# Will this change to a Trainium2 kernel pass its check?

The kernel runs 3 model parts in a row (beit, dsv2, gptneo) on the 8 cores of one Trainium2 chip. It is written with Tile and Bass and kept as a source tree under src/, which a build step joins into one file. The check builds it, runs it in the instruction-level simulator with the race detector on, and compares the outputs with a reference. The source before the change passes.

## The change

~~~diff
--- a/src/beit/stages.py
+++ b/src/beit/stages.py
@@ -60,12 +60,12 @@
         scatter(cc, 0, t.mixr[:], t.mixT[:], "R p (S c) -> S p R c")
         own_rows(k)
         vectors(k)
-        dsv2.tables(k)
-        dsv2.diagonals(k)
+        dsv2.fold_query(k)
         done = {}
         with tc.tile_critical(name="beit_out", done=done):
             nc.sync.wait_ge(s.pe, 1)
-            k.load(done, "beit.wdn", "dsv2.lift")
+            k.load(done, "beit.wdn", "dsv2.wg2")
+            warm(nc, arena, c, 6, 8)
             at = out_proj.project(nc, arena, c, t, s)
             warm(nc, arena, c, 6, 8)
             at = out_proj.norm(nc, arena, c, t, s, at)
@@ -75,14 +75,14 @@
                                  c.cols_a, c.eps6, *[arena.banks[i] for i in (0, 2, 3, 4, 5, 6, 7)]])
         for p, (dst, src) in enumerate(zip(mlp.landing(t), (t.hs0, t.hs1, t.hs2, t.hs3))):
             gather(cc, (1, 2, 13, 14)[p], flat(dst), src[:].rearrange("p k c -> p (k c)"), hold=p == 3)
+        dsv2.tables(k)
         dsv2.fold_own(k)
-        dsv2.fold_query(k)
         gather(cc, 12, k.d.wkv[:], k.d.wkvs[:])
         done = {}
         with tc.tile_critical(name="beit_mlp", done=done):
             nc.sync.wait_ge(s.pe, 1)
             k.load(done, "dsv2.wg0", "dsv2.wg0")
-            warm(nc, arena, c, 6, 3)
+            warm(nc, arena, c, 6, 6)
             at = mlp.up(nc, arena, c, t, s)
             done[(s.pe, at[0])] = [t.wup[:], *[x[:] for x in mlp.landing(t)]]
             at = mlp.down(nc, arena, t, s, at)
--- a/src/common/order.py
+++ b/src/common/order.py
@@ -2,10 +2,10 @@
     "beit.x0", "beit.x1", "beit.x2", "beit.x3", "beit.wq", "beit.wk", "beit.wv", "beit.hank0", "beit.hank1",
     "dsv2.wqr", "beit.wo", "beit.wup",
     "beit.bor", "beit.lsr", "dsv2.cos", "dsv2.sin", "dsv2.grow",
-    "beit.wdn", "dsv2.lift",
+    "beit.wdn", "dsv2.lift", "dsv2.wg2",
     "dsv2.wg0",
-    "gptneo.k0", "gptneo.k1", "dsv2.wo", "dsv2.wu0",
-    "dsv2.wg2", "dsv2.wu2", "dsv2.wg1", "dsv2.wu1", "dsv2.sg1", "dsv2.su1", "dsv2.wd0", "dsv2.wd1", "dsv2.wd2", "dsv2.wd3",
+    "gptneo.k0", "gptneo.k1", "dsv2.wo", "dsv2.wu0", "dsv2.wu2",
+    "dsv2.wg1", "dsv2.wu1", "dsv2.sg1", "dsv2.su1", "dsv2.wd0", "dsv2.wd1", "dsv2.wd2", "dsv2.wd3",
     "gptneo.wq", "gptneo.wk", "gptneo.wv", "gptneo.v0", "gptneo.v1", "gptneo.wo",
 )
 NUMBER = {name: n for n, name in enumerate(ORDER)}
--- a/src/dsv2/plan.py
+++ b/src/dsv2/plan.py
@@ -10,8 +10,8 @@
     "dsv2.wg": ("gate", 0, [128, 16, 880], BF16),
     "dsv2.wu": ("up", 0, [128, 16, 880], BF16),
     "dsv2.wd": ("down", 0, [128, 7, 2048], BF16),
-    "dsv2.diag": ("act", 2048, [128, 16, 128], BF16),
-    "dsv2.down": ("act", 6144, [128, 2, 128], BF16),
+    "dsv2.half": ("act", 2048, [128, 3, 384], F32),
+    "dsv2.halfo": ("act", 2048, [128, 576], F32),
     "dsv2.gown": ("const", 9984, [128, 2], F32),
     "dsv2.qtab": ("const", 3200, [128, 384], F32),
     "dsv2.cs": ("const", 4736, [128, 3, 128], BF16),
--- a/src/dsv2/stages.py
+++ b/src/dsv2/stages.py
@@ -16,6 +16,7 @@
         with tc.tile_critical(name="dsv2_entry", done=done):
             nc.sync.wait_ge(s.pe, 3)
             k.load(done, "gptneo.k0", "dsv2.wu0")
+            warm(nc, arena, c, 4, 8)
             at = latents.norm(nc, arena, c, t, s)
             query.piece(nc, arena, t, 0)
             query.piece(nc, arena, t, 1)
@@ -26,7 +27,7 @@
             done[(s.dve, at[2])] = [arena.banks[3][:]]
             at = query.last_piece(nc, arena, t, s, at)
             settle(done, s, at, [t.wqc, t.latn, t.ktmp, t.krot, t.kcs, t.small, t.hT, t.rall, t.rq, t.qn, t.qr, t.qtab,
-                                 c.eye, c.ones32, c.cols_b, c.eps6, *[arena.banks[i] for i in (1, 2, 4, 7)]])
+                                 c.eye, c.ones, c.ones32, c.cols_b, c.eps6, *[arena.banks[i] for i in (1, 2, 4, 7)]])
         gather(cc, 2, beit.flat(t.lat), t.lsrc[:].rearrange("p k c -> p (k c)"))
         beit.rows(k)
         done = {}
--- a/src/dsv2/start.py
+++ b/src/dsv2/start.py
@@ -3,23 +3,19 @@
 def fold_own(k):
     s, t, done = k.s, k.d, {}
     with k.tc.tile_critical(name="dsv2_fold", done=done):
-        at = weights.fold_own(k.nc, k.arena, k.c, t, s, k.on_dve, (0, 0, 0, 0))
-        settle(done, s, at, [t.gown, t.down, t.wkvo, t.wkvs, k.c.eye, k.c.cols_b, k.arena.banks[3], k.arena.banks[7]])
-def diagonals(k):
-    s, t, done = k.s, k.d, {}
-    with k.tc.tile_critical(name="dsv2_diag", done=done):
-        at = weights.diagonals(k.nc, k.c, t, s)
-        settle(done, s, at, [t.diag, k.c.eye, k.c.cols_b])
+        at = weights.fold_own(k.nc, k.c, t, s, k.on_dve)
+        settle(done, s, at, [t.gown, t.halfo, t.wkvo, t.wkvs, k.c.cols_b])
 def fold_query(k):
     s, t, done = k.s, k.d, {}
     with k.tc.tile_critical(name="dsv2_fold_q", done=done):
-        at = weights.fold_query(k.nc, k.arena, k.c, t, s)
-        settle(done, s, at, [t.diag, t.wqr, t.wqc, *[k.arena.banks[i] for i in (0, 1, 2, 6)]])
+        at = weights.fold_query(k.nc, k.c, t, s)
+        settle(done, s, at, [t.half, t.wqr, t.wqc, k.c.cols_b])
 def tables(k):
     s, t, done = k.s, k.d, {}
     with k.tc.tile_critical(name="dsv2_tables", done=done):
         at = weights.tables(k.nc, k.arena, k.c, t, s, config.SCALE, k.on_dve)
-        settle(done, s, at, [t.cs, t.cst, t.kcs, t.tab, t.town, t.grow, t.gates, t.qtab, k.c.eye, k.c.ones, k.arena.banks[1], k.arena.banks[7]])
+        settle(done, s, at, [t.cs, t.cst, t.kcs, t.tab, t.town, t.grow, t.gates, t.qtab, k.c.eye, k.c.ones,
+                             *[k.arena.banks[i] for i in (1, 6, 7)]])
 def landing(k):
     return [k.d.hT[:, p, :, :, :] for p in range(4)]
 
--- a/src/dsv2/weights.py
+++ b/src/dsv2/weights.py
@@ -2,58 +2,49 @@
 from concourse import mybir
 from src.common.consts import first_column
 from src.common.order import NUMBER
-from src.common.pe import accumulate, empty, turn
+from src.common.pe import turn
+from src.common.warm import warm
 from src.common.sems import RING
 ALU = mybir.AluOpType
 ACT = mybir.ActivationFunctionType
-def diagonals(nc, c, t, s):
+def fold_query(nc, c, t, s):
     g = first_column("dsv2_g_a")
-    for j in range(16):
-        d = nc.scalar.activation(t.diag[:, j, :], c.eye[:], ACT.Copy, scale=c.cols_b[:, g + j:g + j + 1])
-    d.then_inc(s.act, 1)
-    return 0, 1, 0, 0
-def fold_query(nc, arena, c, t, s):
     load = NUMBER["dsv2.wqr"]
-    nc.tensor.wait_ge(s.ring[load % RING], 16 * (load // RING + 1))
+    for engine in (nc.scalar, nc.vector):
+        engine.wait_ge(s.ring[load % RING], 16 * (load // RING + 1))
     for k in range(8):
-        out = arena.bank((0, 2, 1, 6)[k % 4], 384)
-        if k >= 4:
-            nc.tensor.wait_ge((s.act, s.dve)[k % 2], k // 2 - 1)
-        nc.tensor.matmul(out, t.diag[:, k, :], t.wqr[:, k, :], start=True, stop=False)
-        nc.tensor.matmul(out, t.diag[:, 8 + k, :], t.wqr[:, 8 + k, :], start=False, stop=True).then_inc(s.pe, 1)
-        (nc.scalar, nc.vector)[k % 2].wait_ge(s.pe, k + 1)
-        empty(nc, s, k % 2 == 0, t.wqc[:, k, :].rearrange("p (h c) -> p h c", h=2)[:, :, 0:192], out.rearrange("p (h c) -> p h c", h=2))
+        half = t.half[:, k % 3, :]
+        if k >= 3:
+            nc.scalar.wait_ge(s.dve, k - 2)
+        nc.scalar.activation(half, t.wqr[:, k, :], ACT.Copy, scale=c.cols_b[:, g + k:g + k + 1]).then_inc(s.act, 1)
+        nc.vector.wait_ge(s.act, k + 1)
+        nc.vector.scalar_tensor_tensor(t.wqc[:, k, :].rearrange("p (h c) -> p h c", h=2)[:, :, 0:192],
+                                       t.wqr[:, 8 + k, :].rearrange("p (h c) -> p h c", h=2), c.cols_b[:, g + 8 + k:g + 9 + k],
+                                       half.rearrange("p (h c) -> p h c", h=2), ALU.mult, ALU.add).then_inc(s.dve, 1)
     w = t.wqc[:, :, :].rearrange("p k (h c) -> p k h c", h=2)
-    nc.vector.wait_ge(s.act, 4)
-    nc.vector.wait_ge(s.dve, 4)
+    nc.vector.wait_ge(s.dve, 8)
     nc.vector.tensor_copy(w[:, :, :, 192:224], w[:, :, :, 160:192])
     nc.vector.tensor_copy(w[:, :, :, 224:256], w[:, :, :, 128:160]).then_inc(s.dve, 1)
-    return 8, 4, 5, 0
-def fold_own(nc, arena, c, t, s, pid, at):
-    pe, act, dve, pool = at
+    return 0, 8, 9, 0
+def fold_own(nc, c, t, s, pid):
     g = first_column("dsv2_g_a")
     gains = c.cols_b[:, g:g + 16].rearrange("p (n k) -> p n k", n=2)
     nc.vector.tensor_copy(t.gown[:].unsqueeze(2), gains[:, :, bass.ds(pid, 1)]).then_inc(s.dve, 1)
-    nc.vector.wait_ge(s.dve, dve + 1)
-    for n in range(2):
-        last = nc.vector.tensor_scalar(t.down[:, n, :], c.eye[:], t.gown[:, n:n + 1], None, ALU.mult)
-    last.then_inc(s.dve, 1)
-    nc.tensor.wait_ge(s.own, 32)
-    nc.tensor.wait_ge(s.dve, dve + 2)
-    for bank, cols in ((7, slice(0, 512)), (3, slice(512, 576))):
-        out = arena.bank(bank, cols.stop - cols.start)
-        accumulate(nc, out, ((t.down[:, n, :], t.wkvo[:, n, cols]) for n in range(2))).then_inc(s.pe, 1)
-    nc.scalar.wait_ge(s.pe, pe + 1)
-    empty(nc, s, True, t.wkvs[:, 0:512], arena.bank(7))
-    nc.vector.wait_ge(s.pe, pe + 2)
-    empty(nc, s, False, t.wkvs[:, 512:576], arena.bank(3, 64))
-    return pe + 2, act + 1, dve + 3, pool
+    for engine in (nc.scalar, nc.vector):
+        engine.wait_ge(s.own, 32)
+    nc.scalar.wait_ge(s.dve, 1)
+    nc.scalar.activation(t.halfo[:], t.wkvo[:, 0, :], ACT.Copy, scale=t.gown[:, 0:1]).then_inc(s.act, 1)
+    nc.vector.wait_ge(s.dve, 1)
+    nc.vector.wait_ge(s.act, 1)
+    nc.vector.scalar_tensor_tensor(t.wkvs[:], t.wkvo[:, 1, :], t.gown[:, 1:2], t.halfo[:], ALU.mult, ALU.add).then_inc(s.dve, 1)
+    return 0, 1, 2, 0
 def tables(nc, arena, c, t, s, scale, pid):
     for name, engine in (("grow", nc.tensor), ("cos", nc.vector), ("sin", nc.vector)):
         load = NUMBER["dsv2." + name]
         engine.wait_ge(s.ring[load % RING], 16 * (load // RING + 1))
     gates = arena.bank(1, 384)
     nc.tensor.matmul(gates, c.ones[0:1, :], t.grow[:], start=True, stop=True).then_inc(s.pe, 1)
+    warm(nc, arena, c, 6, 3)
     cos, sin = (t.cst[:, n, :].rearrange("p (i c) -> p i c", i=3) for n in range(2))
     nc.vector.tensor_copy(t.cs[:, :, 0:64].rearrange("p i (d c) -> p i d c", d=2), cos.unsqueeze(2).broadcast_to([128, 3, 2, 32]))
     nc.vector.tensor_copy(t.cs[:, :, 96:128], sin)
@@ -62,6 +53,7 @@
     out = arena.bank16(7)
     nc.tensor.wait_ge(s.dve, 1)
     turn(nc, out, (t.cs[:, i, :] for i in range(3)), c.eye).then_inc(s.pe, 1)
+    warm(nc, arena, c, 6, 8)
     nc.vector.wait_ge(s.pe, 1)
     nc.vector.tensor_copy(t.gates[:, 0, :], gates)
     nc.vector.tensor_copy(t.gates[0:64, 1, :], gates[0:64, :])
~~~

## Review

The diff moves dsv2.fold_query and dsv2.tables, moves dsv2.wg2 in ORDER and adds it to the load of beit_out, and adds warm products. The question here is how src/beit/stages.py orders its critical sections, loads and gathers around the moved calls.

~~~text
$ cat -n src/beit/stages.py | sed -n '1,80p'
1	from src.beit import attention as mix
2	from src.beit import finish, loads, mlp, norm_in, out_proj, qkv
3	from src.common import consts, stream
4	from src.common.exchange import EVERY, gather, scatter
5	from src.common.sems import settle
6	from src.common.warm import warm
7	from src.dsv2 import loads as dsv2_loads
8	from src.dsv2 import start as dsv2
9	def flat(x):
10	    return x[:].rearrange("p r k c -> p r (k c)")
11	def start(k):
12	    nc, c, s, t, d = k.nc, k.c, k.s, k.b, k.d
13	    nc.scalar.preload_act_table_set("natural_log_exp_and_others")
14	    done = {}
15	    with k.tc.tile_critical(name="loads_in", done=done):
16	        k.load(done, "beit.x0", "beit.hank1")
17	        k.on_sp = nc.sync.partition_id()
18	    with k.tc.tile_critical(name="pid_dve", done={(s.dve, 1): []}):
19	        k.on_dve = nc.vector.partition_id()
20	        nc.vector.nop().then_inc(s.dve, 1)
21	    consts.build(nc, c)
22	    done = {}
23	    with k.tc.tile_critical(name="own", done=done):
24	        out_proj.choose(nc, c, t, s, k.on_dve)
25	        done[(s.dve, 2)] = [t.sel[:], c.eye[:]]
26	        k.pid = nc.gpsimd.partition_id()
27	        nc.gpsimd.nop().then_inc(s.pool, 1)
28	        done[(s.pool, 1)] = []
29	def vectors(k):
30	    arena, c, s, t, done = k.arena, k.c, k.s, k.b, {}
31	    with k.tc.tile_critical(name="beit_vec", done=done):
32	        at = out_proj.vectors(k.nc, arena, c, t, s)
33	        settle(done, s, at, [t.lsa, t.lsr, t.bls, c.cols_a, c.ones, arena.banks[3]])
34	def own_rows(k):
35	    t, done = k.b, {}
36	    with k.tc.tile_critical(name="beit_own", done=done):
37	        out_proj.own_rows(k.nc, k.arena, t).then_inc(k.s.pe, 1)
38	        done[(k.s.pe, 1)] = [t.sel[:], t.x[:], k.arena.banks[5][:]]
39	def attention(k):
40	    nc, tc, arena, c, s, t = k.nc, k.tc, k.arena, k.c, k.s, k.b
41	    done = {}
42	    with tc.tile_critical(name="beit_in", done=done):
43	        nc.sync.wait_ge(s.pe, 1)
44	        sp = k.load(done, "dsv2.wqr", "dsv2.wqr")
45	        sp = stream.own(nc, s, done, dsv2_loads.own_tiles(k.d, k.ins, k.on_sp), k.d.wkvo, sp)
46	        k.load(done, "beit.wo", "dsv2.grow", sp)
47	        warm(nc, arena, c, 5, 12)
48	        consts.load_first(nc, c, s, k.ins)
49	        consts.load_columns(nc, c, s, k.ins)
50	        at = norm_in.run(nc, arena, c, t, s)
51	        done.update({(s.dve, at[2] + 1): [c.cols_a[:]], (s.dve, at[2] + 3): [c.cols_b[:]]})
52	        at = qkv.run(nc, arena, c, t, s, at)
53	        at = mix.run(nc, arena, c, t, s, at)
54	        settle(done, s, at, [t.x, t.h, t.hT, t.stats, t.aggr, t.small, t.wq, t.wk, t.wv, t.qT, t.kT, t.v, t.p, t.pt, t.mixT, t.hank,
55	                             t.gb, c.eye, c.flip, c.ones, c.first, c.rows_a, c.rows_b, c.eps6, *arena.banks])
56	def feed_forward(k):
57	    nc, tc, arena, c, s, t = k.nc, k.tc, k.arena, k.c, k.s, k.b
58	    land = [t.mixr, *mlp.landing(t), t.yall0, t.yall1, t.yall2, t.yall3, k.d.hT, k.d.rall, k.d.wkv]
59	    with tc.collective(replica_groups=EVERY, shared_outs=[x[:] for x in land], sems=15) as cc:
60	        scatter(cc, 0, t.mixr[:], t.mixT[:], "R p (S c) -> S p R c")
61	        own_rows(k)
62	        vectors(k)
63	        dsv2.tables(k)
64	        dsv2.diagonals(k)
65	        done = {}
66	        with tc.tile_critical(name="beit_out", done=done):
67	            nc.sync.wait_ge(s.pe, 1)
68	            k.load(done, "beit.wdn", "dsv2.lift")
69	            at = out_proj.project(nc, arena, c, t, s)
70	            warm(nc, arena, c, 6, 8)
71	            at = out_proj.norm(nc, arena, c, t, s, at)
72	            done.update({(s.act, at[1] - 1): [t.hs0[:]], (s.dve, at[2] - 1): [t.hs1[:]], (s.act, at[1]): [t.hs2[:]], (s.dve, at[2]): [t.hs3[:]]})
73	            at = out_proj.turn_residual(nc, arena, c, t, s, at)
74	            settle(done, s, at, [t.mixr, t.wo, t.lsa, t.bor, t.x1, t.stats, t.aggr, t.small, t.hn, t.x1bT, t.bls, c.eye, c.eye32, c.halves, c.ones,
75	                                 c.cols_a, c.eps6, *[arena.banks[i] for i in (0, 2, 3, 4, 5, 6, 7)]])
76	        for p, (dst, src) in enumerate(zip(mlp.landing(t), (t.hs0, t.hs1, t.hs2, t.hs3))):
77	            gather(cc, (1, 2, 13, 14)[p], flat(dst), src[:].rearrange("p k c -> p (k c)"), hold=p == 3)
78	        dsv2.fold_own(k)
79	        dsv2.fold_query(k)
80	        gather(cc, 12, k.d.wkv[:], k.d.wkvs[:])
~~~

The lines show tables and diagonals ahead of beit_out at lines 63-64, fold_own and fold_query after the gathers at 78-79, and wkv gathered at 80. The question here is where src/dsv2/plan.py places gate, act and the other dsv2 tiles.

~~~text
$ cat -n src/dsv2/plan.py | sed -n '1,80p'
1	from src.common.arena import BF16, F32
2	TABLE = {
3	    "dsv2.wqr": ("raw", 0, [128, 16, 384], BF16),
4	    "dsv2.wkv": ("raw", 12288, [128, 8, 576], BF16),
5	    "dsv2.wkvo": ("raw", 21504, [128, 2, 576], BF16),
6	    "dsv2.wkvs": ("raw", 23808, [128, 576], BF16),
7	    "dsv2.wqc": ("attn", 0, [128, 8, 512], BF16),
8	    "dsv2.lift": ("attn", 17408, [128, 4, 512], BF16),
9	    "dsv2.wo": ("attn", 21504, [128, 16, 256], BF16),
10	    "dsv2.wg": ("gate", 0, [128, 16, 880], BF16),
11	    "dsv2.wu": ("up", 0, [128, 16, 880], BF16),
12	    "dsv2.wd": ("down", 0, [128, 7, 2048], BF16),
13	    "dsv2.diag": ("act", 2048, [128, 16, 128], BF16),
14	    "dsv2.down": ("act", 6144, [128, 2, 128], BF16),
15	    "dsv2.gown": ("const", 9984, [128, 2], F32),
16	    "dsv2.qtab": ("const", 3200, [128, 384], F32),
17	    "dsv2.cs": ("const", 4736, [128, 3, 128], BF16),
18	    "dsv2.kcs": ("const", 5504, [64, 128], BF16),
19	    "dsv2.cst": ("const", 7296, [128, 2, 96], BF16),
20	    "dsv2.tab": ("const", 7680, [128, 384], BF16),
21	    "dsv2.town": ("const", 8448, [128, 64], BF16),
22	    "dsv2.grow": ("const", 8960, [1, 384], BF16),
23	    "dsv2.gates": ("const", 5760, [128, 2, 384], BF16),
24	    "dsv2.lsrc": ("const", 7296, [128, 5, 64], BF16),
25	    "dsv2.latn": ("const", 7936, [64, 512], BF16),
26	    "dsv2.krot": ("const", 8960, [64, 2, 64], BF16),
27	    "dsv2.ktmp": ("const", 9216, [64, 2, 64], F32),
28	    "dsv2.small": ("const", 9728, [128, 64], F32),
29	    "dsv2.hT": ("attn", 8192, [128, 4, 8, 2, 64], BF16),
30	    "dsv2.rall": ("act", 0, [1, 8, 64], F32),
31	    "dsv2.rq": ("act", 2048, [128, 384], F32),
32	    "dsv2.lat": ("early", 8192, [128, 8, 5, 64], BF16),
33	    "dsv2.mix0": ("early", 13312, [128, 8, 384], BF16),
34	    "dsv2.mix1": ("early", 19456, [128, 8, 384], BF16),
35	    "dsv2.resid": ("early", 25600, [128, 6, 2, 64], BF16),
36	    "dsv2.qn": ("early", 27648, [128, 2, 384], BF16),
37	    "dsv2.qr": ("early", 29184, [128, 2, 384], BF16),
38	    "dsv2.kn": ("early", 30720, [128, 2, 384], BF16),
39	    "dsv2.v": ("early", 32256, [128, 3, 256], BF16),
40	    "dsv2.pt": ("early", 33792, [128, 2, 3, 384], BF16),
41	    "dsv2.p": ("early", 38400, [128, 3, 384], BF16),
42	    "dsv2.latv": ("act", 2048, [128, 4, 384], BF16),
43	    "dsv2.mixs0": ("act", 5120, [128, 384], BF16),
44	    "dsv2.mixs1": ("act", 5888, [128, 384], BF16),
45	    "dsv2.x2T": ("raw", 24576, [128, 2, 384], F32),
46	    "dsv2.residg": ("act", 6656, [128, 2, 384], BF16),
47	    "dsv2.xgs0": ("early", 35328, [128, 192], BF16),
48	    "dsv2.xgs1": ("early", 35712, [128, 192], BF16),
49	    "dsv2.xgs2": ("early", 36096, [128, 384], BF16),
50	    "dsv2.sq": ("early", 36864, [128, 2, 384], BF16),
51	    "dsv2.ssrow": ("early", 38400, [1, 384], F32),
52	    "dsv2.x2n": ("act", 5376, [128, 3, 256], F32),
53	    "dsv2.xg0": ("early", 0, [128, 8, 384], BF16),
54	    "dsv2.xg1": ("early", 6144, [128, 8, 384], BF16),
55	    "dsv2.ssall": ("early", 40960, [8, 384], F32),
56	    "dsv2.rst": ("early", 27648, [128, 384], F32),
57	    "dsv2.rstg": ("early", 29184, [128, 2, 384], F32),
58	    "dsv2.t1": ("early", 32256, [128, 2, 384], F32),
59	    "dsv2.t2": ("early", 35328, [128, 2, 384], F32),
60	    "dsv2.sil": ("early", 38400, [128, 2, 384], BF16),
61	    "dsv2.hid": ("act", 0, [128, 7, 384], BF16),
62	    "dsv2.ysrc0": ("early", 13312, [128, 2048], BF16),
63	    "dsv2.ysrc1": ("early", 17408, [128, 2048], BF16),
64	    "dsv2.ysrc2": ("early", 21504, [128, 2048], BF16),
65	    "dsv2.yall0": ("gate", 0, [128, 8, 256], BF16),
66	    "dsv2.yall1": ("gate", 4096, [128, 8, 256], BF16),
67	    "dsv2.y16all": ("gate", 12288, [128, 8, 256], BF16),
68	    "dsv2.y1all0": ("up", 0, [128, 8, 256], BF16),
69	    "dsv2.y1all1": ("up", 4096, [128, 8, 256], BF16),
70	    "dsv2.y1all2": ("up", 8192, [128, 8, 256], BF16),
71	    "dsv2.four": ("up", 12288, [128, 4, 256], F32),
72	    "dsv2.y16s": ("gate", 22016, [128, 16, 16], BF16),
73	    "dsv2.y1n0": ("gate", 25088, [128, 256], BF16),
74	    "dsv2.y1n1": ("gate", 25600, [128, 256], BF16),
75	    "dsv2.y1n2": ("gate", 26112, [128, 256], BF16),
76	}
~~~

The same plan file decides the slots of half and halfo. The question here is which places in the whole of src/ name the regions act, gate and up.

~~~text
$ grep -rnE '"(act|gate|up)"' src
src/gptneo/norm.py:27:    nc.scalar.wait_ge(*h.mark("act", nc.scalar.activation(t.rst[:], arena.bank(6, 16), ACT.Ln, bias=c.eps5[:], scale=1.0 / 2048)))
src/gptneo/norm.py:28:    return h.mark("act", nc.scalar.activation(t.rst[:], t.rst[:], ACT.Exp, scale=-0.5))
src/gptneo/plan.py:9:    "gptneo.oall": ("gate", 16384, [128, 8, 256], BF16),
src/gptneo/plan.py:10:    "gptneo.xT": ("up", 20480, [128, 16, 16], BF16),
src/gptneo/plan.py:11:    "gptneo.cen": ("up", 20992, [128, 16, 16], F32),
src/gptneo/plan.py:12:    "gptneo.sq": ("up", 22016, [128, 16, 16], BF16),
src/gptneo/plan.py:13:    "gptneo.hg": ("up", 23040, [128, 16, 17], BF16),
src/gptneo/plan.py:14:    "gptneo.rst": ("up", 23584, [128, 16], F32),
src/gptneo/plan.py:15:    "gptneo.qf": ("up", 23808, [128, 32], F32),
src/gptneo/plan.py:16:    "gptneo.qb": ("up", 23936, [128, 32], BF16),
src/gptneo/plan.py:17:    "gptneo.vn": ("up", 24000, [128, 32], F32),
src/gptneo/plan.py:18:    "gptneo.prod": ("up", 24128, [128, 32], F32),
src/gptneo/plan.py:19:    "gptneo.sT": ("up", 24256, [128, 32], F32),
src/gptneo/plan.py:20:    "gptneo.pT": ("up", 24384, [128, 32], BF16),
src/gptneo/plan.py:21:    "gptneo.mix": ("up", 24448, [128, 32], BF16),
src/gptneo/plan.py:22:    "gptneo.small": ("up", 24512, [32, 16], F32),
src/gptneo/plan.py:23:    "gptneo.diag": ("up", 24576, [32, 32], F32),
src/gptneo/plan.py:24:    "gptneo.p": ("up", 24704, [32, 128], BF16),
src/gptneo/plan.py:25:    "gptneo.os": ("up", 24960, [128, 16, 16], BF16),
src/gptneo/plan.py:26:    "gptneo.xb": ("up", 25472, [128, 16, 16], F32),
src/gptneo/plan.py:27:    "gptneo.o": ("up", 26496, [128, 2, 128], BF16),
src/gptneo/plan.py:28:    "gptneo.pe": ("up", 27008, [32, 129], F32),
src/gptneo/plan.py:29:    "gptneo.kn": ("up", 27552, [128, 32], F32),
src/gptneo/attention.py:22:    nc.vector.wait_ge(*h.mark("act", nc.scalar.activation(t.pe[:], sc, ACT.Exp, bias=m[:, 0:1], accum_out=m[:, 1:2])))
src/common/arena.py:7:    "gate": (10752, 28160),
src/common/arena.py:8:    "up": (38912, 28160),
src/common/arena.py:13:    "act": (198656, 13984),
src/common/counts.py:2:    ENGINES = ("pe", "act", "dve", "pool")
src/common/sems.py:4:        self.pe, self.act, self.dve, self.pool, self.sp = (tc.alloc_semaphore(n) for n in ("pe", "act", "dve", "pool", "sp"))
src/beit/plan.py:18:    "beit.p": ("act", 2048, [128, 3, 512], BF16),
src/beit/plan.py:21:    "beit.lsa": ("up", 1024, [128, 512], BF16),
src/beit/plan.py:22:    "beit.bor": ("up", 2048, [1, 1024], BF16),
src/beit/plan.py:23:    "beit.lsr": ("up", 4096, [1, 1024], BF16),
src/beit/plan.py:24:    "beit.hs0": ("act", 8192, [128, 2, 64], BF16),
src/beit/plan.py:25:    "beit.hs1": ("act", 8448, [128, 2, 64], BF16),
src/beit/plan.py:26:    "beit.hs2": ("act", 8704, [128, 2, 64], BF16),
src/beit/plan.py:27:    "beit.hs3": ("act", 8960, [128, 2, 64], BF16),
src/beit/plan.py:28:    "beit.x1bT": ("act", 9216, [128, 8, 64], F32),
src/beit/plan.py:29:    "beit.hall0": ("up", 10240, [128, 8, 2, 64], BF16),
src/beit/plan.py:30:    "beit.hall1": ("up", 12288, [128, 8, 2, 64], BF16),
(85 lines in all)
~~~

The plan puts half and halfo at act 2048 and wqc at attn 0 for 8192 bytes; the grep shows beit.p in act at 2048, further beit tiles in act from 8192 and others in up. In the diff fold_query and tables wait on ring semaphores, fold_own waits on own, and all three end in settle. The question here is how src/common/sems.py defines settle and the semaphores.

~~~text
$ cat -n src/common/sems.py | sed -n '1,60p'
1	RING = 24
2	class Sems:
3	    def __init__(self, tc):
4	        self.pe, self.act, self.dve, self.pool, self.sp = (tc.alloc_semaphore(n) for n in ("pe", "act", "dve", "pool", "sp"))
5	        self.own = tc.alloc_semaphore("own")
6	        self.first = tc.alloc_semaphore("first")
7	        self.cols_a, self.cols_b = tc.alloc_semaphore("cols_a"), tc.alloc_semaphore("cols_b")
8	        self.ring = [tc.alloc_semaphore(f"ring{i}") for i in range(RING)]
9	def settle(done, s, at, tensors):
10	    for sem, value in zip((s.pe, s.act, s.dve, s.pool), at):
11	        if value:
12	            done.setdefault((sem, value), []).extend(x[:] for x in tensors)
~~~

The stream module carries the loads, and its counting is decisive for the moved wg2. The question here is how src/common/stream.py waits on the ring.

~~~text
$ cat -n src/common/stream.py | sed -n '1,80p'
1	from src.common.order import NUMBER, ORDER
2	from src.common.sems import RING
3	def issue(nc, s, loads, done, first, last, at=0):
4	    numbers = range(NUMBER[first], NUMBER[last] + 1)
5	    for i, n in enumerate(numbers):
6	        dst, src, tensor = loads[ORDER[n]]
7	        if n >= RING:
8	            nc.sync.wait_ge(s.ring[n % RING], 16 * (n // RING))
9	        nc.sync.dma_start(dst, src).then_inc(s.ring[n % RING], 16)
10	        nc.sync.nop().then_inc(s.sp, 1)
11	        done[(s.sp, at + i + 1)] = [tensor[:]]
12	    return at + len(numbers)
13	def own(nc, s, done, pairs, tensor, at):
14	    for dst, src in pairs:
15	        nc.sync.dma_start(dst, src).then_inc(s.own, 16)
16	    nc.sync.nop().then_inc(s.sp, 1)
17	    done[(s.sp, at + 1)] = [tensor[:]]
18	    return at + 1
~~~

stream.py line 8 waits for the previous ring use from load 24 on (the condition is on line 7), and ORDER gives wg2 number 19 after the change. The question here is which ranges the load calls name, in the whole of src/.

~~~text
$ grep -rnE 'k\.load\(|wg2|wu2|"wg|"wu|NUMBER\[' src
src/gptneo/attention.py:28:    for load in (NUMBER["gptneo.v0"], NUMBER["gptneo.v1"]):
src/gptneo/weights.py:6:    load = NUMBER[f"gptneo.k{h}"]
src/gptneo/out_proj.py:11:    load = NUMBER["gptneo.wo"]
src/gptneo/qkv.py:9:    w, load = getattr(t, name), NUMBER["gptneo." + name]
src/common/stream.py:4:    numbers = range(NUMBER[first], NUMBER[last] + 1)
src/common/order.py:8:    "dsv2.wg2", "dsv2.wu2", "dsv2.wg1", "dsv2.wu1", "dsv2.sg1", "dsv2.su1", "dsv2.wd0", "dsv2.wd1", "dsv2.wd2", "dsv2.wd3",
src/beit/stages.py:16:        k.load(done, "beit.x0", "beit.hank1")
src/beit/stages.py:44:        sp = k.load(done, "dsv2.wqr", "dsv2.wqr")
src/beit/stages.py:46:        k.load(done, "beit.wo", "dsv2.grow", sp)
src/beit/stages.py:68:            k.load(done, "beit.wdn", "dsv2.lift")
src/beit/stages.py:84:            k.load(done, "dsv2.wg0", "dsv2.wg0")
src/beit/norm_in.py:11:    load, var, rstd = NUMBER[f"beit.x{i}"], t.aggr[:, i, 1:2], t.small[:, i:i + 1]
src/beit/mlp.py:12:    load = NUMBER["beit.wup"]
src/beit/mlp.py:32:    load = NUMBER["beit.wdn"]
src/beit/attention.py:12:    for n in (NUMBER["beit.hank0"], NUMBER["beit.hank1"]):
src/beit/out_proj.py:25:    for load in (NUMBER["beit.bor"], NUMBER["beit.lsr"]):
src/beit/out_proj.py:33:    load = NUMBER["beit.wo"]
src/beit/loads.py:13:    for name, w, key in (("wo", t.wo, "w_o"), ("wup", t.wup, "w_up"), ("wdn", t.wdn, "w_down")):
src/beit/qkv.py:13:    for n in (NUMBER["beit.wq"], NUMBER["beit.wk"]):
src/beit/qkv.py:36:        load = NUMBER["beit.wv"]
src/dsv2/stages.py:18:            k.load(done, "gptneo.k0", "dsv2.wu0")
src/dsv2/stages.py:64:        k.load(done, "dsv2.wg2", "gptneo.wo")
src/dsv2/down.py:11:        load = NUMBER["dsv2." + part]
src/dsv2/experts.py:11:        load = NUMBER["dsv2." + part]
src/dsv2/lift.py:9:    load = NUMBER["dsv2.lift"]
src/dsv2/weights.py:16:    load = NUMBER["dsv2.wqr"]
src/dsv2/weights.py:53:        load = NUMBER["dsv2." + name]
src/dsv2/out_proj.py:11:    load = NUMBER["dsv2.wo"]
~~~

The load entries of dsv2 decide which columns wg2 fills. The question here is what src/dsv2/loads.py maps for wg0, wg1, wg2 and the others.

~~~text
$ cat -n src/dsv2/loads.py | sed -n '1,60p'
1	import concourse.bass as bass
2	from src.dsv2.config import SPLIT
3	def tiles(ap):
4	    return ap.rearrange("(k p) n -> p k n", p=128)
5	def loads(t, ins):
6	    out = {"dsv2.wqr": (t.wqr[:], tiles(ins["dsv2_w_q"][:, :]), t.wqr),
7	           "dsv2.lift": (t.lift[:], tiles(ins["dsv2_w_lift"][:, :]), t.lift),
8	           "dsv2.wo": (t.wo[:], tiles(ins["dsv2_w_o"][:, :]), t.wo)}
9	    for w, name, a, b in ((t.wg, "g", "dsv2_w_gate", "dsv2_w_sg"), (t.wu, "u", "dsv2_w_up", "dsv2_w_su")):
10	        expert = tiles(ins[a][0, :, :])
11	        for part, cols in (("0", slice(0, SPLIT[0])), ("2", slice(*SPLIT)), ("1", slice(SPLIT[1], 704))):
12	            out[f"dsv2.w{name}{part}"] = (w[:, :, cols], expert[:, :, cols], w)
13	        out[f"dsv2.s{name}1"] = (w[:, :, 704:880], tiles(ins[b][:, :]), w)
14	    down, shared = ins["dsv2_w_down"], ins["dsv2_w_sd"]
15	    out["dsv2.wd0"] = (t.wd[:, 0:5, :], tiles(down[0, 0:640, :]), t.wd)
16	    out["dsv2.wd1"] = (t.wd[0:64, 5, :], down[0, 640:704, :], t.wd)
17	    out["dsv2.wd2"] = (t.wd[64:128, 5, :], shared[0:64, :], t.wd)
18	    out["dsv2.wd3"] = (t.wd[0:112, 6, :], shared[64:176, :], t.wd)
19	    for n, name in enumerate(("cos", "sin")):
20	        out["dsv2." + name] = (t.cst[:, n, :], ins["dsv2_" + name][:, :].rearrange("(p i) c -> p (i c)", i=3), t.cst)
21	    out["dsv2.grow"] = (t.grow[:], ins["dsv2_gates"][:, 0].unsqueeze(0), t.grow)
22	    return out
23	def own_tiles(t, ins, pid):
24	    for n in range(2):
25	        yield t.wkvo[:, n, :], ins["dsv2_w_kv"][bass.ds(pid * 128 + 1024 * n, 128), :]
~~~

Sequence of the stages is needed for the lives of the banks and slots. The question here is what src/dsv2/stages.py runs, with which loads and waits.

~~~text
$ cat -n src/dsv2/stages.py | sed -n '1,80p'
1	from contextlib import contextmanager
2	from src.beit import stages as beit
3	from src.beit.finish import row_tiles as beit_rows
4	from src.common.counts import Counts, finish
5	from src.common.exchange import EVERY, credit, gather, hold, scatter
6	from src.common.sems import settle
7	from src.common.warm import warm
8	from src.dsv2 import attention as mix
9	from src.dsv2.config import HALVES
10	from src.dsv2 import down as out_sums, experts as hidden, finish as total, latents, lift, out_proj, query
11	from src.gptneo import stages as gptneo
12	def attention(k):
13	    nc, tc, arena, c, s, t = k.nc, k.tc, k.arena, k.c, k.s, k.d
14	    with tc.collective(replica_groups=EVERY, shared_outs=[x[:] for x in (t.lat, t.mix0, t.mix1)], sems=3) as cc:
15	        done = {}
16	        with tc.tile_critical(name="dsv2_entry", done=done):
17	            nc.sync.wait_ge(s.pe, 3)
18	            k.load(done, "gptneo.k0", "dsv2.wu0")
19	            at = latents.norm(nc, arena, c, t, s)
20	            query.piece(nc, arena, t, 0)
21	            query.piece(nc, arena, t, 1)
22	            at = latents.turn(nc, arena, c, t, s, at)
23	            done[(s.dve, at[2])] = [t.lsrc[:], arena.banks[0][:], arena.banks[5][:]]
24	            query.piece(nc, arena, t, 2)
25	            at = query.roots(nc, arena, c, t, s, at)
26	            done[(s.dve, at[2])] = [arena.banks[3][:]]
27	            at = query.last_piece(nc, arena, t, s, at)
28	            settle(done, s, at, [t.wqc, t.latn, t.ktmp, t.krot, t.kcs, t.small, t.hT, t.rall, t.rq, t.qn, t.qr, t.qtab,
29	                                 c.eye, c.ones32, c.cols_b, c.eps6, *[arena.banks[i] for i in (1, 2, 4, 7)]])
30	        gather(cc, 2, beit.flat(t.lat), t.lsrc[:].rearrange("p k c -> p (k c)"))
31	        beit.rows(k)
32	        done = {}
33	        with tc.tile_critical(name="dsv2_mix", done=done):
34	            at = lift.run(nc, arena, c, t, s, k.on_dve)
35	            at, first = mix.run(nc, arena, c, t, s, at)
36	            done[(s.act, first)] = [t.mixs0[:]]
37	            settle(done, s, at, [t.lat, t.latv, t.lift, t.kn, t.v, t.qn, t.qr, t.p, t.pt, t.small, t.mixs1, t.hT, t.resid, t.residg,
38	                                 c.eye, c.mask, c.cols_b, *arena.banks])
39	        for h, (dst, src) in enumerate(((t.mix0, t.mixs0), (t.mix1, t.mixs1))):
40	            gather(cc, h, dst[:], src[:])
41	        for h in range(2):
42	            gptneo.keys(k, h)
43	def experts(k):
44	    nc, tc, arena, c, s, t = k.nc, k.tc, k.arena, k.c, k.s, k.d
45	    with tc.collective(replica_groups=EVERY, shared_outs=[x[:] for x in (t.xg0, t.xg1, t.ssall)], sems=4) as cc:
46	        done = {}
47	        with tc.tile_critical(name="dsv2_out", done=done):
48	            warm(nc, arena, c, 3, 3)
49	            at = out_proj.run(nc, arena, c, t, s)
50	            done.update({(s.dve, 1): [t.xgs0[:]], (s.dve, 2): [t.xgs1[:]], (s.dve, 5): [t.xgs2[:]], (s.dve, 7): [t.x2T[:]]})
51	            settle(done, s, at, [t.wo, t.mix0, t.mix1, t.resid, t.residg, t.sq, t.ssrow, c.ones, c.eye, c.cols_b,
52	                                 *[arena.banks[i] for i in (0, 1, 2, 3, 4)]])
53	        for i, tokens in enumerate(HALVES):
54	            gather(cc, i, t.xg0[:, :, tokens], (t.xgs0, t.xgs1)[i][:])
55	        gather(cc, 2, t.xg1[:], t.xgs2[:])
56	        gather(cc, 3, t.ssall[:], t.ssrow[:], "R p c -> S (R p) c")
57	    done = {}
58	    with tc.tile_critical(name="dsv2_x2rows", done=done):
59	        at = total.residual_rows(nc, arena, c, t, s)
60	        settle(done, s, at, [t.x2T, t.x2n, c.eye32, arena.banks[5], arena.banks[6]])
61	    done = {}
62	    with tc.tile_critical(name="dsv2_up", done=done):
63	        nc.sync.wait_ge(s.pe, 1)
64	        k.load(done, "dsv2.wg2", "gptneo.wo")
65	        warm(nc, arena, c, 7, 8)
66	        at = hidden.up(nc, arena, c, t, s)
67	        settle(done, s, at, [t.xg0, t.xg1, t.wg, t.wu, t.ssall, t.rst, t.rstg, t.gates, t.t1, t.t2, t.sil, t.hid, c.ones, c.eye, c.ones32,
68	                             c.eps6, *[arena.banks[i] for i in (0, 1, 2, 3, 4, 7)]])
69	@contextmanager
70	def sums(k):
71	    t, g = k.d, k.g
72	    land = [t.yall0, t.yall1, t.y16all, t.y1all0, t.y1all1, t.y1all2, g.oall]
73	    with k.tc.collective(replica_groups=EVERY, shared_outs=[x[:] for x in land], sems=9) as cc:
74	        yield cc
75	def last_tokens(k, cc):
76	    nc, arena, s, t = k.nc, k.arena, k.s, k.d
77	    done = {}
78	    with k.tc.tile_critical(name="dsv2_last", done=done):
79	        nc.vector.clobber_nop([nc.vector.lower_ap(x[:]) for x in beit_rows(k.b)])
80	        at = out_sums.last_tokens(nc, arena, t, s, k.pid)
~~~

The warm products are new in several sections. The question here is which operands and bank region src/common/warm.py touches, and whether it increments a semaphore.

~~~text
$ cat -n src/common/warm.py | sed -n '1,40p'
1	def warm(nc, arena, c, bank, n):
2	    for _ in range(n):
3	        nc.tensor.matmul(arena.bank(bank), c.ones[:], c.eye[:].unsqueeze(1).broadcast_to([128, 4, 128]), start=True, stop=True)
~~~

src/dsv2/stages.py line 64 loads from dsv2.wg2 to gptneo.wo, and no hunk changes it; with wg2 at 19 of ORDER that range also repeats wg0, k0, k1, dsv2.wo and wu0. Warm writes a bank without incrementing. Hazards: (a) repeated loads and ring counts, (b) wqc, half and halfo slots, (c) banks 6 and 4 under warm, (d) cols_b, wqr and own waits, (e) gate bytes for early wg2. For (a): which waits guard the weights in experts.py?

~~~text
$ cat -n src/dsv2/experts.py | sed -n '1,70p'
1	from concourse import mybir
2	from src.common.norms import inv_root
3	from src.common.order import NUMBER
4	from src.common.sems import RING
5	from src.dsv2.config import HALVES, HID_TILES
6	ALU = mybir.AluOpType
7	ACT = mybir.ActivationFunctionType
8	def half(nc, arena, t, s, w, name, bank, j, m, tokens=slice(0, 384)):
9	    n = HID_TILES[j]
10	    for part in {0: (f"w{name}0",), 2: (f"w{name}2",), 3: (f"w{name}1",), 5: (f"s{name}1",)}.get(j, ()) if m == 0 else ():
11	        load = NUMBER["dsv2." + part]
12	        nc.tensor.wait_ge(s.ring[load % RING], 16 * (load // RING + 1))
13	    for r in range(8):
14	        mm = nc.tensor.matmul(arena.bank(bank, 384, rows=n)[:, tokens], w[:, 2 * r + m, j * 128:j * 128 + n], (t.xg0, t.xg1)[m][:, r, tokens],
15	                              start=m == 0 and r == 0 and tokens.start == 0, stop=m == 1 and r == 7)
16	    return mm
17	def inverse_root(nc, arena, c, t, s):
18	    ss = arena.bank(4, 384)
19	    nc.tensor.matmul(ss, c.ones32[0:8, :], t.ssall[:], start=True, stop=True).then_inc(s.pe, 1)
20	    nc.scalar.wait_ge(s.pe, 3)
21	    inv_root(nc, s, 0, t.rst[:], ss, c.eps6[:], 1.0 / 2048)
22	    nc.vector.wait_ge(s.act, 2)
23	    for i in range(2):
24	        nc.vector.tensor_tensor(t.rstg[:, i, :], t.rst[:], t.gates[:, i, :], ALU.mult).then_inc(s.dve, 1)
25	def up(nc, arena, c, t, s):
26	    for tokens in HALVES:
27	        for j in range(2):
28	            half(nc, arena, t, s, t.wg, "g", j, j, 0, tokens)
29	            half(nc, arena, t, s, t.wu, "u", 2 + j, j, 0, tokens)
30	    for j, n in enumerate(HID_TILES):
31	        b = j % 2
32	        if j >= 2:
33	            nc.tensor.wait_ge(s.dve, 3 * (j - 2) + 3)
34	            half(nc, arena, t, s, t.wg, "g", b, j, 0)
35	        half(nc, arena, t, s, t.wg, "g", b, j, 1).then_inc(s.pe, 1)
36	        if j >= 2:
37	            nc.tensor.wait_ge(s.dve, 3 * (j - 2) + 4)
38	            half(nc, arena, t, s, t.wu, "u", 2 + b, j, 0)
39	        half(nc, arena, t, s, t.wu, "u", 2 + b, j, 1).then_inc(s.pe, 1)
40	        if j == 0:
41	            inverse_root(nc, arena, c, t, s)
42	        of_gate, of_up = (1, 2) if j == 0 else (2 * j + 2, 2 * j + 3)
43	        t1, t2, sil = t.t1[0:n, b, :], t.t2[0:n, b, :], t.sil[0:n, b, :]
44	        scale = t.rst[0:n, :] if j == 6 else t.rstg[0:n, 1 if j == 5 else 0, :]
45	        nc.vector.wait_ge(s.pe, of_gate)
46	        if j == 0:
47	            nc.vector.wait_ge(s.dve, 2)
48	        nc.vector.tensor_tensor(t1, arena.bank(b, 384, rows=n), t.rst[0:n, :], ALU.mult).then_inc(s.dve, 1)
49	        nc.scalar.wait_ge(s.dve, 3 * j + 3)
50	        nc.scalar.activation(sil, t1, ACT.Silu).then_inc(s.act, 1)
51	        nc.vector.wait_ge(s.pe, of_up)
52	        nc.vector.tensor_tensor(t2, arena.bank(2 + b, 384, rows=n), scale, ALU.mult).then_inc(s.dve, 1)
53	        nc.vector.wait_ge(s.act, j + 3)
54	        nc.vector.wait_ge(s.dve, 3 * j + 4)
55	        nc.vector.tensor_tensor(t.hid[0:n, j, :], t2, sil, ALU.mult).then_inc(s.dve, 1)
56	    return 15, 9, 23, 0
~~~

In experts.py lines 12-14 PE waits on the ring for each part and then reads wg or wu; a repeated load of wg2 would be unawaited there, because ring 19 holds 16 already. Hazard (a) fires on lines read: stages.py line 64 keeps dsv2.wg2 as its first load. The SP entry of Tile, finish.py and mlp.py were not read. The question left is whether the check reports this as a data race.

## Verdict

1. ORDER moves dsv2.wg2 from number 24 to 19, ahead of wg0 (20), k0, k1, dsv2.wo (23) and wu0 (24). beit_out now loads it.
2. src/dsv2/stages.py line 64 still loads from dsv2.wg2 to gptneo.wo. Before, that range began after wu0. Now it repeats wg2, wg0, k0, k1, dsv2.wo and wu0, since stream.py line 4 takes all numbers between.
3. In dsv2_up SP waits for pe 1, which experts.py line 35 gives at j=0, and then issues the repeated DMAs; stream.py line 8 adds a wait for ring 0 at 16 before the repeated wu0, which an earlier load has met. PE goes on reading wu at j=0 and wg at j=1. Its ring waits (20 at 16, 0 at 32) were met by the first loads, so nothing orders these reads with the new writes.
4. Ring 19 gets 32 while PE waits for 16 at j=2: a semaphore race is possible too, but the data race likely comes first.
5. Other hazards: half ends at act 6656, below hs0 at 8192; wqc ends at attn 8192, where hT starts. Warm banks 6 and 4 are in the settle lists of tables, beit_out and dsv2_entry. fold_query waits for the ring of wqr and fold_own for own, and within each the scalar and vector engines wait for one another's counts. Ordering of cols_b by Tile remains unread, so open, but weighs less.

Forecast: data race.

## The check

~~~text
tile_stack_beit_dsv2_gptneo.py: 47 modules, 1758 lines
E   concourse.bass_interp.WorkerRaceCondition: Worker process crashed during simulation: 1 (exit code 1), 2 (exit code 1), 3 (exit code 1), 4 (exit code 1), 5 (exit code 1), 6 (exit code 1), 7 (exit code 1), 8 (exit code 1)
E   Worker 1 raised bass_rust.RaceCondition: Single-core race (core 0)
E   READ(timed_kernel/dsv2.wg_171) without proper synchronization with prior op WRITE(timed_kernel/dsv2.wg_171) that updates ring19 to 32, but this READ only waited on ring19 >= 16. The prior op is SDMA packets on HWDGE queue of SP (qSPDynamicHW) engines 0,1,2,3,4,5,6,7,8,9,10,11,12,13,14,15 (#27 on engine 0).
E   Prior Instruction I-1735 :  SP DMACopy wait:S[sp]>=22 out=[dt.bfloat16@timed_kernel/dsv2.wg_171_set+256:[[14080, 128], [880, 16], [1, 128]]] in=[dt.bfloat16@dsv2_w_gate_set+256:[[704, 128], [90112, 16], [1, 128]]] queue=qSPDynamicHW mode=Copy oob_is_err=True cce_op=AluOpType.bypass single_packet=False ant_dge_precooked=True  update:S[ring19]+=16 layer=timed_kernel
E   Current Instruction I-1930 :  PE Matmult wait:S[ring19]>=16 out=[dt.float32@bank0_set:[[512, 128], [1, 384]]] in=[dt.bfloat16@timed_kernel/dsv2.xg0_214_set:[[3072, 128], [1, 384]], dt.bfloat16@timed_kernel/dsv2.wg_171_set+256:[[14080, 128], [1, 128]]] start_tensor_calc=True stop_tensor_calc=False tile_size=(128, 128) tile_position=(0, 0)  layer=timed_kernel
E   Prior WRITE AP: PhysicalAccessPattern(ap=[[14080, 128], [880, 16], [1, 128]], offset=256, dtype=dt.bfloat16, dynamic_ap_info=None, memref='timed_kernel/dsv2.wg_171', memsetref='timed_kernel/dsv2.wg_171_set', shape_register=None, bass_ap=None)
E   Current READ AP: PhysicalAccessPattern(ap=[[14080, 128], [1, 128]], offset=256, dtype=dt.bfloat16, dynamic_ap_info=None, memref='timed_kernel/dsv2.wg_171', memsetref='timed_kernel/dsv2.wg_171_set', shape_register=None, bass_ap=None)
E   Shadow view of prior WRITE:501
E   Shadow view of current READ:1410
E   Prior Instruction Traceback:
E     File "test_sim_stack_beit_dsv2_gptneo.py", line 1161, in test_tile_stack_beit_dsv2_gptneo
E       _rtest()
E     File "test_sim_stack_beit_dsv2_gptneo.py", line 867, in test_tile_stack_beit_dsv2_gptneo
E       _ret = tile_stack_beit_dsv2_gptneo_kernel(tc, ins, outs)
E     File "src/main.py:6, in tile_stack_beit_dsv2_gptneo_kernel
E       schedule__run(tc, ins, outs)
E     File "src/schedule.py:33, in schedule__run
E       dsv2_stages__experts(k)
E     File "src/dsv2/stages.py:65, in dsv2_stages__experts
E       k.load(done, "dsv2.wg2", "gptneo.wo")
E     File "src/schedule.py:24, in load
E       return common_stream__issue(self.nc, self.s, self.loads, done, first, last, at)
E     File "src/common/stream.py:9, in common_stream__issue
E       nc.sync.dma_start(dst, src).then_inc(s.ring[n % common_sems__RING], 16)
E   Current Instruction Traceback:
E     File "test_sim_stack_beit_dsv2_gptneo.py", line 1161, in test_tile_stack_beit_dsv2_gptneo
E       _rtest()
E     File "test_sim_stack_beit_dsv2_gptneo.py", line 867, in test_tile_stack_beit_dsv2_gptneo
E       _ret = tile_stack_beit_dsv2_gptneo_kernel(tc, ins, outs)
E     File "src/main.py:6, in tile_stack_beit_dsv2_gptneo_kernel
E       schedule__run(tc, ins, outs)
E     File "src/schedule.py:33, in schedule__run
E       dsv2_stages__experts(k)
E     File "src/dsv2/stages.py:67, in dsv2_stages__experts
E       at = dsv2_experts__up(nc, arena, c, t, s)
E     File "src/dsv2/experts.py:34, in dsv2_experts__up
E       dsv2_experts__half(nc, arena, t, s, t.wg, "g", b, j, 0)
E     File "src/dsv2/experts.py:14, in dsv2_experts__half
E       mm = nc.tensor.matmul(arena.bank(bank, 384, rows=n)[:, tokens], w[:, 2 * r + m, j * 128:j * 128 + n], (t.xg0, t.xg1)[m][:, r, tokens],
E   caused by RuntimeError: in instruction I-1930: OpDebugInfo(OpDebugInfoData { op_name: None, tensorizer_id: None, filename: Some("tile_stack_beit_dsv2_gptneo.py"), lineno: Some(1003), bass_funcname: Some("dsv2_experts__half"), kernel_name: Some("test_tile_stack_beit_dsv2_gptneo:timed_kernel"), 
E   (The other workers' errors are in this exception's `raised`, and on stderr.)
1 failed
~~~

## Finding the cause

Yes, the check reports a data race: PE read dsv2.wg after ring19 >= 16 while the DMA from stages.py line 65 raises ring19 to 32. The question now is which load calls the changed src/ holds, and whether any range besides line 65 repeats numbers.

~~~text
$ grep -rnE 'k\.load\(|"dsv2.wg2"|"dsv2.wu2"|"dsv2.wg0"' src
src/common/order.py:5:    "beit.wdn", "dsv2.lift", "dsv2.wg2",
src/common/order.py:6:    "dsv2.wg0",
src/common/order.py:7:    "gptneo.k0", "gptneo.k1", "dsv2.wo", "dsv2.wu0", "dsv2.wu2",
src/beit/stages.py:16:        k.load(done, "beit.x0", "beit.hank1")
src/beit/stages.py:44:        sp = k.load(done, "dsv2.wqr", "dsv2.wqr")
src/beit/stages.py:46:        k.load(done, "beit.wo", "dsv2.grow", sp)
src/beit/stages.py:67:            k.load(done, "beit.wdn", "dsv2.wg2")
src/beit/stages.py:84:            k.load(done, "dsv2.wg0", "dsv2.wg0")
src/dsv2/stages.py:18:            k.load(done, "gptneo.k0", "dsv2.wu0")
src/dsv2/stages.py:65:        k.load(done, "dsv2.wg2", "gptneo.wo")
~~~

The grep over src/ shows the complete list of load calls: line 65 of src/dsv2/stages.py repeats numbers 19 to 24, and the other calls follow each other without overlap. The question is whether the check passes once that range starts at dsv2.wu2.

The message names I-1930, a PE Matmult of src/dsv2/experts.py line 14 that reads columns 256 to 383 of dsv2.wg (offset 256), after ring19 >= 16, and I-1735, an SP DMA from src/dsv2/stages.py line 65 that writes the same columns and raises ring19 to 32. The change to ORDER gives dsv2.wg2 number 19, and src/beit/stages.py line 67 loads it in beit_out, which brings ring19 to 16. Line 65 still starts at dsv2.wg2, so stream.py issues numbers 19 to 24 (wg2, wg0, k0, k1, dsv2.wo, wu0) a second time. The wait of PE is met by the first load and does not cover the second write. The missed line is line 65; the range should begin after wu0 at number 24, which is dsv2.wu2 at 25.

~~~diff
--- a/src/dsv2/stages.py
+++ b/src/dsv2/stages.py
@@ -62,7 +62,7 @@
     done = {}
     with tc.tile_critical(name="dsv2_up", done=done):
         nc.sync.wait_ge(s.pe, 1)
-        k.load(done, "dsv2.wg2", "gptneo.wo")
+        k.load(done, "dsv2.wu2", "gptneo.wo")
         warm(nc, arena, c, 7, 8)
         at = hidden.up(nc, arena, c, t, s)
         settle(done, s, at, [t.xg0, t.xg1, t.wg, t.wu, t.ssall, t.rst, t.rstg, t.gates, t.t1, t.t2, t.sil, t.hid, c.ones, c.eye, c.ones32,
~~~

The repeated DMAs vanish, ring19 stays at 16 and each ORDER entry is loaded once. The race on dsv2.wg should be cured, and the check likely passes; the unread Tile ordering around the moved sections is the remaining doubt.

~~~text
tile_stack_beit_dsv2_gptneo.py: 47 modules, 1758 lines
Relative error of output 0 in the simulator: 3.510e-03
Relative error of output 1 in the simulator: 5.937e-03
Relative error of output 2 in the simulator: 6.653e-03
1 passed
~~~

## Why

The change moves dsv2.wg2 to number 19 in src/common/order.py and loads it in beit_out, but line 65 of src/dsv2/stages.py still starts its range at dsv2.wg2. Since stream.py issues every number of a range, wg2, wg0, k0, k1, dsv2.wo and wu0 are loaded twice. The repeated DMA of wg2 raises ring19 to 32, while the PE matmul in src/dsv2/experts.py that reads those columns waited only for ring19 >= 16: a RaceCondition on dsv2.wg. With the range started at dsv2.wu2 and nothing else altered, the check passed; the runs do not isolate the other five repeats. In these runs, the version that failed issued six ORDER entries twice, whereas the source before the change and the version that passed issue each entry once.

Read before the verdict: src/beit/stages.py:1-80, src/dsv2/plan.py:1-80, src/common/sems.py:1-60, src/common/stream.py:1-80, src/dsv2/loads.py:1-60, src/dsv2/stages.py:1-80, src/common/warm.py:1-40, src/dsv2/experts.py:1-70.
